# Will this change to a Trainium2 kernel pass its check?

The kernel runs 3 model parts in a row (w2v, aftf, olmo1) on the 8 cores of one Trainium2 chip. It is written with Tile and Bass and kept as a source tree under src/, which a build step joins into one file. The check builds it, runs it in the instruction-level simulator with the race detector on, and compares the outputs with a reference. The source before the change passes.

## The change

~~~diff
--- a/src/aftf/own.py
+++ b/src/aftf/own.py
@@ -26,7 +26,7 @@
         for block in self.w_o:
             block.done()
         return first
-    def second_norm(self):
+    def second_norm(self, fill):
         cols, wide = self.env.cols, [P, KT, OWN]
         load = tables.switch(self.env, tables.LOGEXP)
         self.norm.mean()
--- a/src/aftf/plan.py
+++ b/src/aftf/plan.py
@@ -13,47 +13,53 @@
         env = self.env
         env.cols.load(env, env.hold, 7, "rest", VECTORS + more_vectors, env.nc.sync)
         self.near = Near(env, side)
-    def enter(self, x, space, land):
+    def enter(self, x, space, land, w2v):
         env, self.x, self.space = self.env, x, space
         load = tables.switch(env, tables.LOGEXP)
         norm = own.first_norm(env, space, x)
         h = space.tile([P, KT, OWN], BF16, "aftf_h")
         self.mixed = space.tile([P, TOKENS], BF16, "aftf_mix")
         norm.mean()
-        norm.variance(load, then=tables.GELU)
+        w2v.turn_next()
+        norm.variance(load)
+        w2v.root()
+        tables.switch(env, tables.GELU)
         own.gather_norm(env, norm, h, land)
+        w2v.norm_rest()
         self.features = Features(env, space.over(), self.weights, land, self.near.turned)
     def keys(self):
         self.features.keys()
         self.env.stream.more(2, self.features.first)
         return self.features.first
-    def mix(self, land):
+    def mix(self, land, fill):
         f = self.features
         f.values()
         f.turn_keys()
+        fill(1)
         f.denominator()
         f.gates()
         f.turn_values()
+        fill(1)
         f.mix(self.mixed[:])
         self.env.links.scatter([(land[:], self.mixed[:])], "R p (S a) -> S p R a")
     def project(self, land):
         self.own = own.Own(self.env, self.space.over(), self.x, self.weights.w_o, land)
-        self.env.stream.more(2, self.own.project())
-    def second_norm(self, land):
-        self.own.second_norm()
+        self.env.stream.more(3, self.own.project())
+    def second_norm(self, land, fill):
+        self.own.second_norm(fill)
         self.env.links.gather_halves(land, self.own.h)
         self.shared = SharedMlp(self.env, self.own.space.over(), self.weights, land, self.env.cols["aftf_b_mup"])
     def mlp(self, land, fold, rest):
         env, m = self.env, self.shared
         m.biases()
-        fold.step(18)
-        env.stream.more(3, m.up())
-        fold.step(4)
+        fold.step(8)
+        env.stream.more(4, m.up())
+        fold.step(8)
         m.down()
         m.send(land)
         rest()
-        fold.step(20)
+        fold.step(24)
         y = env.hold.tile([P, KT, OWN], BF16, "y1")
-        env.stream.more(1, m.add_up(land, self.own.z, y))
+        env.stream.more(2, m.add_up(land, self.own.z, y))
         return y
 
--- a/src/common/mlp.py
+++ b/src/common/mlp.py
@@ -13,9 +13,9 @@
     return loads
 class Pass:
     LEAD = 2
-    def __init__(self, env, blocks, h, b_up, acc, banks, space, js=range(HID // BLOCK), cols=slice(None), release=True):
+    def __init__(self, env, blocks, h, b_up, acc, banks, space, js=range(HID // BLOCK), cols=slice(None), release=True, opens=True):
         n = cols.stop - cols.start
-        self.env, self.blocks, self.h, self.b_up, self.acc, self.cols, self.release = env, blocks, h, b_up, acc, cols, release
+        self.env, self.blocks, self.h, self.b_up, self.acc, self.cols, self.release, self.opens = env, blocks, h, b_up, acc, cols, release, opens
         self.tiles, self.at = [j * TILES + i for j in js for i in range(TILES)], 0
         name = f"mlp{cols.start}_{self.tiles[0]}"
         self.new_ups = lambda: [env.arena.bank(b, [P, n], F32, f"{name}_up{b}") for b in banks]
@@ -57,7 +57,7 @@
         self.touched += [self.blocks[2 * j + 1].slot, hid, *self.acc.held]
         wait(nc.tensor, self.act, self.gelu_at.get(n))
         for m in range(KT):
-            start = t == 0 and self.acc.opens_bank(m)
+            start = self.opens and t == 0 and self.acc.opens_bank(m)
             w = self.blocks[2 * j + 1].view[:, i, m * P : (m + 1) * P]
             last = nc.tensor.matmul(self.acc[m][:, self.cols], w, hid[:], start=start, stop=t == HID_TILES - 1, skip_group_check=True)
         self.pe.up(last)
--- a/src/common/norm.py
+++ b/src/common/norm.py
@@ -27,46 +27,50 @@
         names, self.taken = self.taken, []
         return {t: (minus[:, i : i + 1], rstd[:, i : i + 1]) for i, t in enumerate(names)}
 class FeatureNorm:
-    def __init__(self, env, space, bank, z, zb, eps, name, gain=None, bias=None):
+    def __init__(self, env, space, bank, z, zb, eps, name, gain=None, bias=None, kept=None):
         self.env, self.z, self.zb, self.eps, self.n, self.gain, self.bias = env, z, zb, eps, z.shape[2], gain, bias
-        wide = [P, KT, self.n]
+        kept, wide = kept or space, [P, KT, self.n]
         parts = 2 if self.n > P else 1
         self.parts = [slice(i * KT // parts, (i + 1) * KT // parts) for i in range(parts)]
-        self.c = space.tile(wide, F32, f"{name}_centred")
-        self.cg = self.c if gain is None else space.tile(wide, F32, f"{name}_gained")
+        self.c = kept.tile(wide, F32, f"{name}_centred")
         self.sq = space.tile(wide, BF16, f"{name}_square")
-        self.rstd = space.tile([P, self.n], F32, f"{name}_rstd")
+        self.rstd = kept.tile([P, self.n], F32, f"{name}_rstd")
         self.stat = lambda what: env.arena.bank(bank, [P, self.n], F32, f"{name}_{what}")
     def _average(self, x, what):
         out = self.stat(what)
         for k in range(KT):
             self.env.nc.tensor.matmul(out[:], self.env.consts.mean[:], x[:, k, :], start=k == 0, stop=k == KT - 1)
         return out
-    def _spread(self, row):
-        return row.unsqueeze(1).broadcast_to([P, KT // len(self.parts), self.n])
+    def _columns(self, column, half):
+        return column[:, half].unsqueeze(2).broadcast_to([P, KT // len(self.parts), self.n])
     def mean(self):
         nc, mean = self.env.nc, self._average(self.zb, "mean")
+        row = mean[:].unsqueeze(1).broadcast_to([P, KT // len(self.parts), self.n])
         for half in self.parts:
-            nc.vector.tensor_tensor(self.c[:, half, :], self.z[:, half, :], self._spread(mean[:]), ALU.subtract)
+            nc.vector.tensor_tensor(self.c[:, half, :], self.z[:, half, :], row, ALU.subtract)
             nc.scalar.activation(self.sq[:, half, :], self.c[:, half, :], ACT.Square)
+    def gained(self):
         for half in self.parts if self.gain is not None else ():
-            g = self.gain[:, half].unsqueeze(2).broadcast_to([P, KT // len(self.parts), self.n])
-            nc.vector.tensor_tensor(self.cg[:, half, :], self.c[:, half, :], g, ALU.mult)
-    def variance(self, load=None, then=None):
-        var = self._average(self.sq, "var")
-        first, last = inverse_std(self.env, self.rstd[:], var[:], self.eps)
+            self.env.nc.vector.tensor_tensor(self.c[:, half, :], self.c[:, half, :], self._columns(self.gain, half), ALU.mult)
+    def spread(self):
+        self.var = self._average(self.sq, "var")
+    def root(self, load=None, then=None):
+        first, last = inverse_std(self.env, self.rstd[:], self.var[:], self.eps)
         if load is not None:
             keep_behind(self.env, first, load)
         return tables.switch(self.env, then, behind=last) if then else None
+    def variance(self, load=None, then=None):
+        self.spread()
+        self.gained()
+        return self.root(load, then)
     def finish(self, out):
-        nc = self.env.nc
+        nc, row = self.env.nc, self.rstd[:].unsqueeze(1).broadcast_to([P, KT // len(self.parts), self.n])
         for half in self.parts:
-            nc.vector.tensor_tensor(out[:, half, :], self.cg[:, half, :], self._spread(self.rstd[:]), ALU.mult)
-        for k in range(KT if self.bias is not None else 0):
-            if k < KT // 2:
-                nc.scalar.activation(out[:, k, :], out[:, k, :], ACT.Identity, bias=self.bias[:, k : k + 1])
-            else:
-                nc.vector.tensor_scalar(out[:, k, :], out[:, k, :], self.bias[:, k : k + 1], None, ALU.add)
+            product = out if self.bias is None else self.c
+            last = nc.vector.tensor_tensor(product[:, half, :], self.c[:, half, :], row, ALU.mult)
+        for half in self.parts if self.bias is not None else ():
+            last = nc.vector.tensor_tensor(out[:, half, :], self.c[:, half, :], self._columns(self.bias, half), ALU.add)
+        return last
 def bias_through(env, bank, weights, shift, own, out, name):
     tiles = out.shape[1]
     ps = env.arena.bank(bank, [P, tiles], F32, f"{name}_ps")
--- a/src/common/project.py
+++ b/src/common/project.py
@@ -13,9 +13,9 @@
             m = slice(i * self.per, min((i + 1) * self.per, KT))
             if m.start < KT:
                 fn(bank[:, : m.stop - m.start, :], m)
-def project(env, acc, weights, act):
+def project(env, acc, weights, act, ms=range(KT)):
     first = None
-    for m in range(KT):
+    for m in ms:
         for k in range(KT):
             mm = env.nc.tensor.matmul(acc[m], weights(k)[:, m * P : (m + 1) * P], act(k), start=k == 0, stop=k == KT - 1)
             first = first or mm
--- a/src/olmo1/glu.py
+++ b/src/olmo1/glu.py
@@ -27,12 +27,12 @@
                 self._silu(i)
                 self._mult(i)
         return start
-    def rest(self):
+    def rest(self, tiles):
         env, nc = self.env, self.env.nc
         pe, act, dve = (env.counters[n] for n in ("pe", "act", "dve"))
         silu_at, mult_at = {}, {}
         with section(env, "glu", pe, act, dve) as done:
-            for i in range(2, HID_TILES):
+            for i in tiles:
                 wait(nc.tensor, act, silu_at.get(i - 2))
                 gate = pe.up(self._products(i, 0)[-1])
                 wait(nc.tensor, dve, mult_at.get(i - 2))
@@ -48,7 +48,7 @@
             free(done, pe, [*self.unit, *self.sides[0], *self.sides[1]])
             free(done, act, [*self.sides[0], *self.silus])
             free(done, dve, [*self.sides[1], *self.silus, self.hid])
-        for block in self.blocks:
+        for block in self.blocks[: tiles.stop]:
             block.done()
         return self.hid
 class Down:
--- a/src/olmo1/plan.py
+++ b/src/olmo1/plan.py
@@ -1,7 +1,7 @@
 from src.common.base import BF16, D, P
 from src.common.rows import to_rows
 from src.olmo1 import entry, finish, glu
-from src.olmo1.config import OWN, ROW_TILES, WIDTH
+from src.olmo1.config import HID_TILES, OWN, ROW_TILES, WIDTH
 from src.olmo1.fold import Fold
 from src.olmo1.loads import Weights, loads
 from src.w2v.config import NEXT_BYTES_AT, REST_BYTES
@@ -16,10 +16,8 @@
         entry.norm_gather(self.env, self.space, y1, land)
         self.rows = to_rows(self.env, self.space, 4, y1[:], OWN, "y1", copies=2)
     def hidden(self, land):
-        self.fold.step(10)
         self.products = glu.Hidden(self.env, self.space, self.weights.glu, land)
         first = self.products.first()
-        self.fold.step(12)
         self.env.stream.resume(first)
         return first
     def send_rows(self, lands, behind):
@@ -27,7 +25,9 @@
         parts = lands.y1.rearrange("(r t) d -> r t d", t=OWN)
         return self.env.links.to_first([(lambda r: parts[r], self.rows[:, 0:D])], behind)
     def first_half(self):
-        self.hid = self.products.rest()
+        for i in range(2, HID_TILES, 2):
+            self.fold.step(8)
+            self.hid = self.products.rest(range(i, i + 2))
         self.parts = [self.space.tile([P, WIDTH], BF16, f"part{t}") for t in range(ROW_TILES)]
         self.down = glu.Down(self.env, self.weights.down, self.hid)
         return self.down.first(self.parts[0])
--- a/src/schedule.py
+++ b/src/schedule.py
@@ -33,20 +33,19 @@
             aftf.near.exponentials()
             w2v.project(lands.mix)
             w2v.mlp()
-            aftf.enter(w2v.next_tokens(), w2v.space.over(), lands.h1)
-            w2v.fill(8)
-            w2v.turn_next()
+            aftf.enter(w2v.next_tokens(), w2v.space.over(), lands.h1, w2v)
+            w2v.fill(6)
             aftf.near.turn()
             aftf.features.biases()
             odd_sent = w2v.send_next(y0, aftf.keys())
-            aftf.mix(lands.mix1)
+            aftf.mix(lands.mix1, w2v.fill)
             env.links.arrive(odd_sent, [y0])
             w2v.fill(6)
             aftf.project(lands.mix1)
         with session(env, SecondLands(env, y0), 12) as lands:
             fold = olmo1.start_fold(aftf.own.space)
-            aftf.second_norm(lands.h2)
-            w2v.fill(8)
+            aftf.second_norm(lands.h2, w2v.fill)
+            w2v.fill(11)
             y1 = aftf.mlp(lands.share, fold, w2v.finish)
             olmo1.enter(y1, lands.unit)
             first = olmo1.hidden(lands.unit)
--- a/src/w2v/config.py
+++ b/src/w2v/config.py
@@ -17,6 +17,5 @@
 HEAD_ROWS = 1024
 REST_BYTES = 2 * 2048
 NEXT_BYTES_AT = 34 * 1024
-FULL = 2
 VECTORS = ["w2v_b_o", "w2v_g_m", "w2v_b_m", "w2v_b_up", "w2v_b_down"]
 
--- a/src/w2v/own.py
+++ b/src/w2v/own.py
@@ -1,7 +1,7 @@
 import concourse.bass as bass
-from src.common import tables
 from src.common.base import ALU, BF16, D, F32, KT, P
 from src.common.norm import FeatureNorm
+from src.common.order import wait_for
 from src.common.project import Accumulators, project
 from src.common.rows import from_rows
 from src.w2v.config import EPS, EVEN, HEAD_ROWS, ODD, OWN, TAIL
@@ -22,23 +22,23 @@
     for parity, at in ((0, TAIL), (1, TAIL + EVEN)):
         nc.vector.tensor_tensor(out[:, :, at : at + EVEN], ps[:, :, parity::2], b.unsqueeze(2).broadcast_to([P, KT, EVEN]), ALU.add)
     return out
-def out_project(env, w_o, own, res, z, zb):
-    nc = env.nc
-    acc = Accumulators(env, (0, 1, 2), OWN, "w2v_o_ps")
-    first = project(env, acc, lambda k: w_o[k // 4].view[:, k % 4, :], lambda k: own[:, k, :])
-    def add(ps, m):
-        nc.vector.tensor_tensor(z[:, m, :], ps, res[:, m, :], ALU.add)
-        nc.scalar.copy(zb[:, m, :], z[:, m, :])
-    acc.drain(add)
-    env.stream.resume(first)
-    for block in w_o:
-        block.done()
-def add_bias(env, z):
+class Part:
+    def __init__(self, env, w_o, mix, res, z, cols, banks, stat, space, kept, name):
+        n = cols.stop - cols.start
+        self.env, self.w_o, self.mix, self.z, self.res = env, w_o, mix, z[:, :, cols], res[:, :, cols]
+        self.cols, self.acc = cols, Accumulators(env, banks, n, f"{name}_o_ps")
+        self.zb = space.tile([P, KT, n], BF16, f"{name}_zb")
+        gain, bias = env.cols["w2v_g_m"], env.cols["w2v_b_m"]
+        self.norm = FeatureNorm(env, space, stat, self.z, self.zb, EPS, name, gain, bias, kept)
+    def project(self, ms=range(KT)):
+        return project(self.env, self.acc, lambda k: self.w_o[k // 4].view[:, k % 4, :], lambda k: self.mix[:, k, self.cols], ms)
+    def add(self):
+        nc = self.env.nc
+        self.acc.drain(lambda ps, m: nc.vector.tensor_tensor(self.z[:, m, :], ps, self.res[:, m, :], ALU.add))
+        nc.scalar.copy(self.zb[:], self.z)
+    def finish(self, h):
+        return self.norm.finish(h[:, :, self.cols])
+def add_bias(env, z, behind):
     bias = env.cols["w2v_b_down"]
-    env.nc.gpsimd.tensor_tensor(z[:], z[:], bias.unsqueeze(2).broadcast_to([P, KT, OWN]), ALU.add)
-def norm(env, space, z, zb, out):
-    fn = FeatureNorm(env, space, 3, z[:], zb, EPS, "w2v_fn", env.cols["w2v_g_m"], env.cols["w2v_b_m"])
-    fn.mean()
-    fn.variance(then=tables.GELU)
-    fn.finish(out)
+    wait_for(env, env.nc.gpsimd.tensor_tensor(z[:], z[:], bias.unsqueeze(2).broadcast_to([P, KT, OWN]), ALU.add), behind)
 
--- a/src/w2v/plan.py
+++ b/src/w2v/plan.py
@@ -1,12 +1,12 @@
+from src.common import tables
 from src.common.base import BF16, F32, KT, P
 from src.common.mlp import Pass
 from src.common.project import Accumulators
 from src.aftf.config import W2V_BYTES
 from src.w2v import output, own
 from src.w2v.attend import attend
-from src.w2v.config import FULL, NEXT, NEXT_BYTES_AT, OWN, REST, REST_BYTES, VECTORS
+from src.w2v.config import NEXT, NEXT_BYTES_AT, OWN, REST, REST_BYTES, VECTORS
 from src.w2v.loads import Weights, loads
-BLOCKS = 8
 ACC_BANKS = (5, 6, 7)
 class W2v:
     def __init__(self, env):
@@ -17,32 +17,52 @@
         def small_loads():
             env.cols.load(env, env.hold, 6, "w2v", VECTORS, env.nc.sync)
             more_loads()
-            self.rows = own.load_rows(env, side)
+            self.side = side.sub(4096)
+            self.rows = own.load_rows(env, self.side.over())
         attend(env, small_loads, land)
         env.cols.turn(env, "w2v")
     def project(self, land):
-        env, self.space = self.env, self.env.arena.space("work")
+        env, w_o, self.space = self.env, self.weights.w_o, self.env.arena.space("work")
         self.z = self.space.tile([P, KT, OWN], F32, "w2v_z")
         self.h = self.space.tile([P, KT, OWN], BF16, "w2v_h2")
         self.hids = [self.space.sub(1024) for _ in range(2)]
         scratch = self.space.over()
         assert scratch.at - env.arena.base["work"] == W2V_BYTES
-        zb = scratch.tile([P, KT, OWN], BF16, "w2v_zb")
         res = own.residual(env, scratch, *self.rows)
-        own.out_project(env, self.weights.w_o, land, res, self.z, zb)
-        self.hids.insert(0, scratch.sub(1536))
-        own.norm(env, scratch, self.z, zb, self.h)
+        ahead = own.Part(env, w_o, land, res, self.z, NEXT, (0,), 3, scratch, None, "w2v_next")
+        self.behind = own.Part(env, w_o, land, res, self.z, REST, (1, 2), 4, scratch, self.side.over(), "w2v_rest")
+        first = ahead.project()
+        ahead.add()
+        self.behind.project(range(0, KT // 2))
+        ahead.norm.mean()
+        self.behind.project(range(KT // 2, KT))
+        env.stream.resume(first)
+        for block in w_o:
+            block.done()
+        env.stream.pause()
+        ahead.norm.variance(then=tables.GELU)
+        self.normed = ahead.finish(self.h)
     def mlp(self):
         env, b_up = self.env, (self.env.cols.tiles["w2v"], self.env.cols["w2v_b_up"])
         self.acc = Accumulators(env, ACC_BANKS, OWN, "w2v_acc")
-        def part(js, cols, banks, i, release):
-            return Pass(env, self.weights.mlp, self.h, b_up, self.acc, banks, self.hids[i], js, cols, release)
-        part(range(0, FULL), slice(0, OWN), (0, 1, 2), 0, True).run()
-        own.add_bias(env, self.z)
-        part(range(FULL, BLOCKS), NEXT, (0, 1, 2), 1, False).run()
-        env.stream.pause()
-        self.rest = part(range(FULL, BLOCKS), REST, (0, 1), 2, True)
+        def part(cols, banks, i, ahead):
+            return Pass(env, self.weights.mlp, self.h, b_up, self.acc, banks, self.hids[i], cols=cols, release=not ahead, opens=ahead)
+        ahead, norm = part(NEXT, (0, 3), 0, True), self.behind.norm
+        ahead.step(4)
+        self.behind.add()
+        ahead.step(4)
+        norm.mean()
+        ahead.step(4)
+        norm.spread()
+        norm.gained()
+        own.add_bias(env, self.z, self.normed)
+        ahead.run()
+        self.rest = part(REST, (0, 1), 1, False)
         output.add_up(env, self.acc, self.z, self.y, NEXT)
+    def root(self):
+        self.behind.norm.root()
+    def norm_rest(self):
+        self.behind.finish(self.h)
     def next_tokens(self):
         return self.y[:, :, NEXT]
     def fill(self, count):
~~~

## Review

The diff adds the flag opens to Pass in src/common/mlp.py and gives the REST pass opens=False while the NEXT pass opens the accumulator banks. Which semaphores, waits and start flags does Pass set, and which banks and hid tiles does it hold and release?

~~~text
$ cat -n src/common/mlp.py | sed -n '1,80p'
1	from src.common.base import ACT, BF16, F32, KT, P
2	from src.common.section import free, section, wait
3	from src.common.stream import row_tiles
4	HID = 4096
5	BLOCK = 512
6	TILES = BLOCK // P
7	HID_TILES = HID // P
8	def mlp_loads(w_up, w_down):
9	    up, down, loads = row_tiles(w_up), row_tiles(w_down), []
10	    for j in range(HID // BLOCK):
11	        loads.append(up[:, :, j * BLOCK : (j + 1) * BLOCK])
12	        loads.append(down[:, j * TILES : (j + 1) * TILES, :])
13	    return loads
14	class Pass:
15	    LEAD = 2
16	    def __init__(self, env, blocks, h, b_up, acc, banks, space, js=range(HID // BLOCK), cols=slice(None), release=True):
17	        n = cols.stop - cols.start
18	        self.env, self.blocks, self.h, self.b_up, self.acc, self.cols, self.release = env, blocks, h, b_up, acc, cols, release
19	        self.tiles, self.at = [j * TILES + i for j in js for i in range(TILES)], 0
20	        name = f"mlp{cols.start}_{self.tiles[0]}"
21	        self.new_ups = lambda: [env.arena.bank(b, [P, n], F32, f"{name}_up{b}") for b in banks]
22	        self.hids = [space.tile([P, n], BF16, f"{name}_hid{i}") for i in range(self.LEAD + 2)]
23	        self.pe, self.act = env.counters["pe"], env.counters["act"]
24	    def left(self):
25	        return len(self.tiles) + self.LEAD - self.at
26	    def run(self):
27	        self.step(self.left())
28	    def step(self, count):
29	        steps, over = range(self.at, self.at + min(count, self.left())), []
30	        self.at += len(steps)
31	        self.gelu_at, self.touched, self.gelus = {}, [], []
32	        self.ups = self.new_ups()
33	        with section(self.env, "mlp", self.pe, self.act) as done:
34	            for n in steps:
35	                if n < len(self.tiles):
36	                    self._up(n)
37	                if n >= self.LEAD:
38	                    over += self._down(done, n - self.LEAD)
39	            free(done, self.pe, [t for t in self.touched if not any(t is b.slot for b in over)])
40	            free(done, self.act, self.gelus)
41	        for block in over:
42	            block.done()
43	    def _up(self, n):
44	        nc, t, ps, hid = self.env.nc, self.tiles[n], self.ups[n % len(self.ups)], self.hids[n % len(self.hids)]
45	        (j, i), act = divmod(t, TILES), self.h[:, :, self.cols]
46	        self.touched += [self.blocks[2 * j].slot, self.h, ps]
47	        self.gelus += [ps, hid, self.b_up[0]]
48	        wait(nc.tensor, self.act, self.gelu_at.get(n - len(self.ups)))
49	        for k in range(KT):
50	            w = self.blocks[2 * j].view[:, k, i * P : (i + 1) * P]
51	            last = nc.tensor.matmul(ps[:], w, act[:, k, :], start=k == 0, stop=k == KT - 1)
52	        wait(nc.scalar, self.pe, self.pe.up(last))
53	        self.gelu_at[n] = self.act.up(nc.scalar.activation(hid[:], ps[:], ACT.Gelu_apprx_tanh, bias=self.b_up[1][:, t : t + 1]))
54	    def _down(self, done, n):
55	        nc, t, hid = self.env.nc, self.tiles[n], self.hids[n % len(self.hids)]
56	        j, i = divmod(t, TILES)
57	        self.touched += [self.blocks[2 * j + 1].slot, hid, *self.acc.held]
58	        wait(nc.tensor, self.act, self.gelu_at.get(n))
59	        for m in range(KT):
60	            start = t == 0 and self.acc.opens_bank(m)
61	            w = self.blocks[2 * j + 1].view[:, i, m * P : (m + 1) * P]
62	            last = nc.tensor.matmul(self.acc[m][:, self.cols], w, hid[:], start=start, stop=t == HID_TILES - 1, skip_group_check=True)
63	        self.pe.up(last)
64	        if not (self.release and i == TILES - 1):
65	            return []
66	        pair = self.blocks[2 * j : 2 * j + 2]
67	        free(done, self.pe, [b.slot for b in pair if any(t is b.slot for t in self.touched)])
68	        return pair
~~~

The lines show that Pass releases a block pair only with release set, in step through block.done, and that the start of the down products falls only on t == 0 (line 60). The changed NEXT pass thus keeps all its pairs until REST. How do the stream's slots, done, pause, resume and more work in src/common/stream.py, which line 3 imports, and can done be repeated as the glu hunk does?

~~~text
$ cat -n src/common/stream.py | sed -n '1,80p'
1	from src.common.arena import SLOTS
2	from src.common.base import P
3	from src.common.order import wait_for
4	SLOT = 4096
5	class Block:
6	    def __init__(self, stream, srcs):
7	        self.stream, self.srcs, self.views, self.slot, self.over = stream, srcs, None, None, False
8	        assert all(s.shape[0] == P for s in srcs) and sum(s.shape[1] * s.shape[2] for s in srcs) <= SLOT
9	    @property
10	    def view(self):
11	        (one,) = self.views
12	        return one
13	    def done(self):
14	        self.stream.release(self)
15	def fetch(env, sem, tile, transfers, queue=None, behind=None):
16	    with env.tc.tile_critical(name="fetch", done={(sem, 16 * len(transfers)): [tile]}):
17	        wait_for(env, env.tc.active_crit_inst, behind)
18	        for dst, src in transfers:
19	            (queue or env.nc.sync).dma_start(dst, src).then_inc(sem, 16)
20	class Stream:
21	    def __init__(self, env, slots):
22	        self.env, self.slots, self.blocks, self.loaded, self.freed = env, slots, [], 0, 0
23	        self.sems = [env.tc.alloc_semaphore(f"slot{i}") for i in range(SLOTS)]
24	        self.gate, self.paused, self.lent = None, True, 0
25	    def lend(self):
26	        self.lent += 1
27	        return self.sems[SLOTS - self.lent]
28	    def plan(self, loads):
29	        new = [Block(self, src if isinstance(src, list) else [src]) for src in loads]
30	        self.blocks += new
31	        return new
32	    def fill(self, upto):
33	        while self.loaded < min(upto, len(self.blocks)):
34	            block = self.blocks[self.loaded]
35	            slot, at, block.views = self.slots(), 0, []
36	            block.slot = slot
37	            for src in block.srcs:
38	                _, k, n = src.shape
39	                block.views.append(slot[:, at : at + k * n].rearrange("p (k n) -> p k n", k=k))
40	                at += k * n
41	            fetch(self.env, self.sems[self.loaded % SLOTS], slot, list(zip(block.views, block.srcs)), behind=self.gate)
42	            self.loaded += 1
43	    def release(self, block):
44	        block.over = True
45	        while self.freed < len(self.blocks) and self.blocks[self.freed].over:
46	            self.freed += 1
47	        if not self.paused:
48	            self.fill(self.freed + SLOTS)
49	    def pause(self):
50	        self.paused = True
51	    def more(self, count, gate):
52	        self.gate = gate
53	        assert self.loaded + count <= self.freed + SLOTS
54	        self.fill(self.loaded + count)
55	    def resume(self, gate):
56	        self.paused, self.gate = False, gate
57	        self.fill(self.freed + SLOTS)
58	def row_tiles(w):
59	    return w[:, :].rearrange("(k p) n -> p k n", p=P)
60	def row_runs(w):
61	    return w[:, :].rearrange("(p k) n -> p k n", p=P)
~~~

Release sets over on the block, so a repeated done is harmless, and the lines show fill loading up to freed plus SLOTS with an assert in more. A block that is not loaded has no view. How many SLOTS does src/common/arena.py give, named at line 1, and how do its spaces (sub, over) and banks place tiles?

~~~text
$ cat -n src/common/arena.py | sed -n '1,80p'
1	from math import prod
2	from concourse import mybir
3	from src.common.base import KIB
4	SLOT_BYTES = 8 * KIB
5	SLOTS = 17
6	ZONES = dict(hold=11 * KIB, lands=24 * KIB + 512, work=36 * KIB, ring=SLOTS * SLOT_BYTES)
7	SIDE = 12 * KIB
8	LIMIT = 207 * KIB + 768
9	ALIGN = 32
10	BANK_BYTES = 2 * KIB
11	class Arena:
12	    def __init__(self, stack, tc):
13	        assert sum(ZONES.values()) <= LIMIT, sum(ZONES.values())
14	        self.sbuf = stack.enter_context(tc.sbuf_pool(name="arena", bufs=1))
15	        self.psum = stack.enter_context(tc.psum_pool(name="banks", bufs=1))
16	        self.base, at = {}, 0
17	        for name, size in ZONES.items():
18	            self.base[name] = at
19	            at += size
20	    @staticmethod
21	    def base_of_slot(n):
22	        return n * SLOT_BYTES
23	    def space(self, zone, skip=0, size=None):
24	        end = self.base[zone] + (ZONES[zone] if size is None else skip + size)
25	        assert end <= self.base[zone] + ZONES[zone]
26	        return Space(self, zone, self.base[zone] + skip, end)
27	    def bank(self, number, shape, dtype, name):
28	        assert number * BANK_BYTES + prod(shape[1:]) * mybir.dt.size(dtype) <= 8 * BANK_BYTES
29	        return self.psum.tile(shape, dtype, name=name, offset=number * BANK_BYTES)
30	    def banks(self, numbers, shape, dtype, name):
31	        return Turns(lambda i: self.bank(numbers[i % len(numbers)], shape, dtype, name))
32	class Turns:
33	    def __init__(self, make):
34	        self.make, self.count = make, 0
35	    def __call__(self):
36	        self.count += 1
37	        return self.make(self.count - 1)
38	class Space:
39	    def __init__(self, arena, zone, at, end):
40	        self.arena, self.zone, self.at, self.end = arena, zone, at, end
41	    def _take(self, shape, dtype):
42	        at, size = self.at, prod(shape[1:]) * mybir.dt.size(dtype)
43	        self.at += -(-size // ALIGN) * ALIGN
44	        assert self.at <= self.end, f"{self.zone}: {self.at - self.end} bytes too many"
45	        return at
46	    def tile(self, shape, dtype, name):
47	        return self.arena.sbuf.tile(shape, dtype, name=name, offset=self._take(shape, dtype))
48	    def turns(self, n, shape, dtype, name):
49	        places = [self._take(shape, dtype) for _ in range(n)]
50	        return Turns(lambda i: self.arena.sbuf.tile(shape, dtype, name=name, offset=places[i % n]))
51	    def sub(self, size):
52	        at = self.at
53	        self.at += -(-size // ALIGN) * ALIGN
54	        assert self.at <= self.end
55	        return Space(self.arena, self.zone, at, self.at)
56	    def over(self):
57	        return Space(self.arena, self.zone, self.at, self.end)
~~~

src/common/arena.py gives SLOTS = 17 and bare offsets: sub carves bytes off, over reuses those left, and bank places at number times BANK_BYTES. Where does src/schedule.py, from the diff, create side and the stream's slots, and in what order do fills, mlp, entry and mix stand?

~~~text
$ cat -n src/schedule.py | sed -n '1,70p'
1	from contextlib import ExitStack
2	from src.aftf.plan import Aftf
3	from src.common.arena import SIDE, SLOTS, Arena
4	from src.common.base import BF16, D, ENG, P
5	from src.common.columns import Columns
6	from src.common.consts import Consts
7	from src.common.env import Env
8	from src.common.exchange import session
9	from src.common.lands import FirstLands, SecondLands
10	from src.common.section import Counter
11	from src.common.stream import SLOT, Stream
12	from src.olmo1 import config as olmo1_config
13	from src.olmo1.plan import Olmo1
14	from src.w2v.plan import W2v
15	def begin(stack, tc, ins, outs):
16	    env = Env(tc, tc.nc, ins, outs)
17	    env.arena = Arena(stack, tc)
18	    env.hold = env.arena.space("hold")
19	    stack.enter_context(tc.manual_schedule(engines={ENG.PE, ENG.SP, ENG.Activation, ENG.DVE}))
20	    env.consts, env.cols = Consts(env), Columns()
21	    env.counters = {engine: Counter(env, engine) for engine in ("pe", "act", "dve")}
22	    env.stream = Stream(env, env.arena.space("ring").turns(SLOTS, [P, SLOT], BF16, "slot"))
23	    return env
24	def run(tc, ins, outs):
25	    with ExitStack() as stack:
26	        env = begin(stack, tc, ins, outs)
27	        w2v, aftf, olmo1 = W2v(env), Aftf(env), Olmo1(env)
28	        y0 = env.nc.dram_tensor("land_y0", [1280, D], BF16)[:, :]
29	        with session(env, FirstLands(env, y0), 4) as lands:
30	            side = env.arena.space("lands", skip=SIDE)
31	            w2v.attend(lands.mix, side, lambda: aftf.small_loads(side, olmo1_config.VECTORS))
32	            env.cols.turn(env, "rest")
33	            aftf.near.exponentials()
34	            w2v.project(lands.mix)
35	            w2v.mlp()
36	            aftf.enter(w2v.next_tokens(), w2v.space.over(), lands.h1)
37	            w2v.fill(8)
38	            w2v.turn_next()
39	            aftf.near.turn()
40	            aftf.features.biases()
41	            odd_sent = w2v.send_next(y0, aftf.keys())
42	            aftf.mix(lands.mix1)
43	            env.links.arrive(odd_sent, [y0])
44	            w2v.fill(6)
45	            aftf.project(lands.mix1)
46	        with session(env, SecondLands(env, y0), 12) as lands:
47	            fold = olmo1.start_fold(aftf.own.space)
48	            aftf.second_norm(lands.h2)
49	            w2v.fill(8)
50	            y1 = aftf.mlp(lands.share, fold, w2v.finish)
51	            olmo1.enter(y1, lands.unit)
52	            first = olmo1.hidden(lands.unit)
53	            rest_sent = w2v.send_rest(y0, first)
54	            y1_sent = olmo1.send_rows(lands, first)
55	            last = olmo1.first_half()
56	            env.links.store(outs[0][:, :], y0, rest_sent, behind=last)
57	            env.links.store(outs[1][:, :], lands.y1, y1_sent, behind=last)
58	            olmo1.second_half(lands)
~~~

src/schedule.py places side in zone lands behind SIDE and keeps PE, SP, Activation and DVE in program order (line 19). The diff keeps w2v_rest_centred and w2v_rest_rstd in side until norm_rest, after gather_norm into lands.h1. Which bytes do the landing areas in src/common/lands.py, imported at line 9, occupy?

~~~text
$ cat -n src/common/lands.py | sed -n '1,60p'
1	from src.common.base import BF16, CORES, D, KT, P
2	def halves(space, name):
3	    return [space.tile([P, CORES, KT // 2, 64], BF16, f"{name}{i}") for i in range(2)]
4	class FirstLands:
5	    def __init__(self, env, y0):
6	        space = env.arena.space("lands")
7	        self.mix = space.tile([P, CORES, 160], BF16, "land_mix")
8	        self.h1 = space.tile([P, CORES, KT, 64], BF16, "land_h1")
9	        self.mix1 = space.tile([P, CORES, 64], BF16, "land_mix1")
10	        self.y0 = y0
11	    def all(self):
12	        return [*(t[:] for t in (self.mix, self.h1, self.mix1)), self.y0]
13	class SecondLands:
14	    def __init__(self, env, y0):
15	        nc, space = env.nc, env.arena.space("lands")
16	        self.h2 = halves(space, "land_h2")
17	        self.share = [space.tile([P, CORES, KT // 2 * 64], BF16, f"land_part{i}") for i in range(2)]
18	        self.unit = halves(space, "land_unit")
19	        self.y2 = [t[:].rearrange("p r k t -> p r (k t)") for t in self.h2]
20	        self.y0 = y0
21	        self.y1 = nc.dram_tensor("land_y1", [512, D], BF16)[:, :]
22	        self.res = nc.dram_tensor("land_res", [512, 256], BF16)[:, :]
23	    def all(self):
24	        return [*(t[:] for t in (*self.h2, *self.unit, *self.share)), self.y0, self.y1, self.res]
~~~

In src/common/lands.py mix, h1 and mix1 take 2560 + 8192 + 1024 = 11776 bytes, below SIDE = 12288, so gather_norm into h1 misses side. Next hazard: the diff moves fills into aftf.mix and keeps bank 4 until root. Which banks are placed where in src/, and where does the stream plan blocks?

~~~text
$ grep -rnE 'arena\.banks?\(|Accumulators\(|FeatureNorm\(|stream\.(plan|more|resume|pause|lend)|^(FULL|OWN|EVEN|TAIL|REST|NEXT|HID_TILES) *=' src
src/olmo1/config.py:6:HID_TILES = HID // P
src/olmo1/config.py:7:OWN = 64
src/olmo1/plan.py:10:        self.env, self.weights = env, Weights(env.stream.plan(loads(env.ins)))
src/olmo1/plan.py:23:        self.env.stream.resume(first)
src/olmo1/finish.py:11:    ps = env.arena.bank(4 + t, [P, OUT], F32, "share_ps")
src/olmo1/glu.py:9:        self.sides = [[env.arena.bank(2 * side + i, [P, TOKENS], F32, f"glu_ps{side}{i}") for i in range(2)] for side in range(2)]
src/olmo1/glu.py:64:        return [self.env.arena.bank(4 * (1 - t) + c, [P, BANK], F32, "down_ps") for c in range(WIDTH // BANK)]
src/olmo1/entry.py:7:    norm = FeatureNorm(env, space, 3, y1[:], y1, EPS, "olmo_fn")
src/common/norm.py:39:        self.stat = lambda what: env.arena.bank(bank, [P, self.n], F32, f"{name}_{what}")
src/common/norm.py:72:    ps = env.arena.bank(bank, [P, tiles], F32, f"{name}_ps")
src/common/warm.py:5:    ps = env.arena.bank(bank, [P, BANK], F32, "warm_ps")
src/common/mlp.py:7:HID_TILES = HID // P
src/common/mlp.py:21:        self.new_ups = lambda: [env.arena.bank(b, [P, n], F32, f"{name}_up{b}") for b in banks]
src/common/project.py:6:        self.held = [env.arena.bank(b, [P, self.per, n], F32, f"{name}{i}") for i, b in enumerate(numbers)]
src/common/rows.py:4:    ps = env.arena.bank(bank, [tokens, KT, P], BF16, f"{name}_ps")
src/common/rows.py:12:    ps = env.arena.bank(bank, [P, KT, tokens], BF16, f"{name}_ps")
src/common/columns.py:21:        ps = env.arena.bank(bank, [P, total], BF16, f"turn_{group}")
src/aftf/config.py:4:OWN = 64
src/aftf/config.py:6:HID_TILES = 4
src/aftf/near.py:22:            ps = self.env.arena.bank(3 + r % 2, [P, TILES, P], BF16, "near_turn")
src/aftf/mlp.py:11:        self.ups = [env.arena.bank(i, [P, TOKENS], F32, f"aftf_up_ps{i}") for i in range(HID_TILES)]
src/aftf/mlp.py:33:        banks = [env.arena.bank(b, [P, TOKENS], F32, f"aftf_down_ps{b}") for b in range(HID_TILES)]
src/aftf/mlp.py:54:        nc, ps, first = self.env.nc, self.env.arena.bank(4, [P, 2, KT // 2 * OWN], F32, "aftf_sum_ps"), None
src/aftf/plan.py:11:        self.env, self.weights = env, Weights(env.stream.plan(loads(env.ins)))
src/aftf/plan.py:28:        self.env.stream.more(2, self.features.first)
src/aftf/plan.py:41:        self.env.stream.more(2, self.own.project())
src/aftf/plan.py:50:        env.stream.more(3, m.up())
src/aftf/plan.py:57:        env.stream.more(1, m.add_up(land, self.own.z, y))
src/aftf/own.py:7:    return FeatureNorm(env, space, 3, x, x, EPS, "aftf_fn", env.cols["aftf_g_a"])
src/aftf/own.py:19:        self.norm = FeatureNorm(env, space, 4, self.z[:], self.zb, EPS, "aftf_fn2", cols["aftf_g_m"])
src/aftf/own.py:22:        acc = Accumulators(self.env, (3,), OWN, "aftf_o_ps")
src/aftf/features.py:19:        ps = self.env.arena.bank(bank, [P, TOKENS], F32, f"aftf_proj{j}")
src/aftf/features.py:41:        ps = self.env.arena.bank(bank, [P, TILES, P], BF16, f"{name}_turn")
src/aftf/features.py:52:        acc = self.env.arena.bank(bank, [P, TOKENS], F32, f"{name}_ps")
src/w2v/mixing.py:14:        self.ps = env.arena.banks((0,), [P, HEADS, BANK], F32, "exp_ps")
src/w2v/mixing.py:15:        self.sum = env.arena.banks((4,), [P, HEADS, E + 1], F32, "mix_ps")
src/w2v/mixing.py:16:        self.turn_ps = env.arena.banks((5,), [P, P], BF16, "mix_turn")
src/w2v/mixing.py:26:        self.ps = self.env.arena.banks((2, 0), [P, HEADS, BANK], F32, "exp_ps")
src/w2v/mixing.py:27:        self.sum = self.env.arena.banks((4, 6), [P, HEADS, E + 1], F32, "mix_ps")
src/w2v/mixing.py:28:        self.turn_ps = self.env.arena.banks((5, 7), [P, P], BF16, "mix_turn")
(60 lines in all)
~~~

The list shows FeatureNorm of aftf_fn in bank 3 and near_turn in banks 3 and 4; it was cut at 40 of 60 lines. The REST pass takes ups from banks (0, 1), and the diff puts fill(1) after turn_keys and turn_values. Which banks does src/aftf/features.py, found by that list, hold across those two places?

~~~text
$ cat -n src/aftf/features.py | sed -n '1,80p'
1	from src.common.base import ACT, ALU, AX, BF16, F32, KT, P
2	from src.common.norm import bias_through
3	from src.aftf.config import TILES, TOKENS
4	class Features:
5	    def __init__(self, env, space, weights, h, near_t):
6	        self.env, self.weights, self.h, self.near_t, self.first = env, weights, h, near_t, None
7	        flat = [P, TOKENS]
8	        self.heavy, self.held = space.tile(flat, BF16, "heavy"), space.tile(flat, BF16, "heavy_v")
9	        self.gate, self.gated, self.inv = (space.tile(flat, F32, n) for n in ("gate", "gated", "den_inv"))
10	        self.rows = {n: space.tile([P, TILES, P], BF16, f"{n}_rows") for n in ("num", "den")}
11	        self.columns = {n: space.tile([P, 1], F32, n) for n in ("k_top", "k_shift", "half_bq")}
12	    def biases(self):
13	        env, kvq = self.env, self.weights.kvq.views
14	        shift = env.hold.tile([P, KT], BF16, "aftf_shift_a")
15	        env.nc.vector.tensor_copy(shift[:], env.cols["aftf_b_a"])
16	        self.bias = env.hold.tile([P, 3], F32, "kvq_bias")
17	        bias_through(env, 4, lambda j, k: kvq[j][:, k, :], shift, env.cols["aftf_b_k", 3], self.bias[:], "kvq_bias")
18	    def _project(self, j, bank):
19	        ps = self.env.arena.bank(bank, [P, TOKENS], F32, f"aftf_proj{j}")
20	        for k in range(KT):
21	            mm = self.env.nc.tensor.matmul(ps[:], self.weights.kvq.views[j][:, k, :], self.h[:, :, k, :], start=k == 0, stop=k == KT - 1)
22	            self.first = self.first or mm
23	        return ps
24	    def keys(self):
25	        nc, b, ps = self.env.nc, self.bias[:, 0:1], self._project(0, 3)
26	        top, shift = self.columns["k_top"], self.columns["k_shift"]
27	        nc.vector.tensor_reduce(top[:], ps[:], axis=AX.X, op=ALU.max)
28	        nc.vector.tensor_tensor(top[:], top[:], b, ALU.add)
29	        nc.vector.tensor_tensor(shift[:], b, top[:], ALU.subtract)
30	        nc.scalar.activation(self.heavy[:], ps[:], ACT.Exp, bias=shift[:])
31	    def values(self):
32	        ps = self._project(1, 2)
33	        self.env.nc.vector.scalar_tensor_tensor(self.held[:], ps[:], self.bias[:, 1:2], self.heavy[:], ALU.add, ALU.mult)
34	    def gates(self):
35	        nc, ps, half = self.env.nc, self._project(2, 3), self.columns["half_bq"]
36	        nc.gpsimd.tensor_scalar(half[:], self.bias[:, 2:3], 0.5, None, ALU.mult)
37	        nc.scalar.activation(self.gate[:], ps[:], ACT.Tanh, bias=half[:], scale=0.5)
38	        nc.gpsimd.tensor_scalar(self.gate[:], self.gate[:], 1.0, 0.5, ALU.add, ALU.mult)
39	        self.weights.kvq.done()
40	    def _turn(self, x, name, bank):
41	        ps = self.env.arena.bank(bank, [P, TILES, P], BF16, f"{name}_turn")
42	        for t in range(TILES):
43	            self.env.nc.tensor.transpose(ps[:, t, :], x[:, t * P : (t + 1) * P], self.env.consts.identity[:])
44	        return ps
45	    def turn_keys(self):
46	        den = self._turn(self.heavy, "den", 4)
47	        self.env.nc.vector.tensor_copy(self.rows["den"][:], den[:])
48	    def turn_values(self):
49	        num = self._turn(self.held, "num", 2)
50	        self.env.nc.scalar.copy(self.rows["num"][:], num[:])
51	    def _sum(self, name, bank):
52	        acc = self.env.arena.bank(bank, [P, TOKENS], F32, f"{name}_ps")
53	        for r in range(TILES):
54	            c = slice(r * P, TOKENS)
55	            rows, near = self.rows[name][:, r, :], self.near_t[:, r, c]
56	            self.env.nc.tensor.matmul(acc[:, c], rows, near, start=r == 0, stop=r == TILES - 1, skip_group_check=True)
57	        return acc
58	    def denominator(self):
59	        self.env.nc.vector.reciprocal(self.inv[:], self._sum("den", 4)[:])
60	    def mix(self, out):
61	        nc, num = self.env.nc, self._sum("num", 2)
62	        nc.vector.tensor_tensor(self.gated[:], num[:], self.gate[:], ALU.mult)
63	        nc.vector.tensor_tensor(out, self.gated[:], self.inv[:], ALU.mult)
~~~

Features stays in banks 2, 3 and 4, so the REST pass's ups in banks 0 and 1 meet no Features bank in those lines. The diff changes the counts given to more. Which blocks, in what order, do the Weights classes plan?

~~~text
$ grep -rnE 'row_tiles\(|row_runs\(|mlp_loads\(|def loads|loads (\+)?=|loads\.append|return \[\*|blocks\[|iter\(blocks|self\.(w_o|kvq|glu|down|mlp|up|ups|shared|qkv)(, self\.\w+)* = |HID(_TILES)? =' src
src/olmo1/config.py:5:HID = 1024
src/olmo1/config.py:6:HID_TILES = HID // P
src/olmo1/plan.py:32:        self.down = glu.Down(self.env, self.weights.down, self.hid)
src/olmo1/fold.py:11:            w, part = self.blocks[b].view, self.second()
src/olmo1/glu.py:11:        w, c = self.blocks[i // 2 * 2 + side].view, slice((i % 2) * P, (i % 2) * P + P)
src/olmo1/glu.py:47:                    free(done, pe, [b.slot for b in self.blocks[i - 1 : i + 1]])
src/olmo1/glu.py:60:            w = self.blocks[i // 2].view[:, i % 2, cols]
src/olmo1/loads.py:3:def loads(ins):
src/olmo1/loads.py:4:    gate, up, down = (row_tiles(ins[f"olmo1_w_{n}"]) for n in ("gate", "up", "down"))
src/olmo1/loads.py:13:        self.glu, self.down = blocks[:n], blocks[n:]
src/common/stream.py:34:            block = self.blocks[self.loaded]
src/common/stream.py:45:        while self.freed < len(self.blocks) and self.blocks[self.freed].over:
src/common/stream.py:58:def row_tiles(w):
src/common/stream.py:60:def row_runs(w):
src/common/mlp.py:4:HID = 4096
src/common/mlp.py:7:HID_TILES = HID // P
src/common/mlp.py:8:def mlp_loads(w_up, w_down):
src/common/mlp.py:9:    up, down, loads = row_tiles(w_up), row_tiles(w_down), []
src/common/mlp.py:11:        loads.append(up[:, :, j * BLOCK : (j + 1) * BLOCK])
src/common/mlp.py:12:        loads.append(down[:, j * TILES : (j + 1) * TILES, :])
src/common/mlp.py:32:        self.ups = self.new_ups()
src/common/mlp.py:46:        self.touched += [self.blocks[2 * j].slot, self.h, ps]
src/common/mlp.py:50:            w = self.blocks[2 * j].view[:, k, i * P : (i + 1) * P]
src/common/mlp.py:57:        self.touched += [self.blocks[2 * j + 1].slot, hid, *self.acc.held]
src/common/mlp.py:61:            w = self.blocks[2 * j + 1].view[:, i, m * P : (m + 1) * P]
src/common/mlp.py:66:        pair = self.blocks[2 * j : 2 * j + 2]
src/common/lands.py:12:        return [*(t[:] for t in (self.mix, self.h1, self.mix1)), self.y0]
src/common/lands.py:24:        return [*(t[:] for t in (*self.h2, *self.unit, *self.share)), self.y0, self.y1, self.res]
src/aftf/config.py:6:HID_TILES = 4
src/aftf/mlp.py:11:        self.ups = [env.arena.bank(i, [P, TOKENS], F32, f"aftf_up_ps{i}") for i in range(HID_TILES)]
src/aftf/plan.py:45:        self.shared = SharedMlp(self.env, self.own.space.over(), self.weights, land, self.env.cols["aftf_b_mup"])
src/aftf/own.py:13:        self.env, self.space, self.w_o, self.own = env, space, w_o, mix
src/aftf/loads.py:2:def loads(ins):
src/aftf/loads.py:3:    qkv = [row_tiles(ins[f"aftf_w_{n}"]) for n in "kvq"]
src/aftf/loads.py:4:    w_o = row_tiles(ins["aftf_w_o"])
src/aftf/loads.py:5:    return [qkv, w_o[:, 0:4, :], w_o[:, 4:8, :], row_tiles(ins["aftf_w_mup"]), row_tiles(ins["aftf_w_mdown"])]
src/aftf/loads.py:8:        self.kvq, self.w_o, self.up, self.down = blocks[0], blocks[1:3], blocks[3], blocks[4]
src/w2v/loads.py:3:def loads(ins):
src/w2v/loads.py:4:    w_o = row_tiles(ins["w2v_w_o"])
src/w2v/loads.py:5:    return [w_o[:, 0:4, :], w_o[:, 4:8, :], *mlp_loads(ins["w2v_w_up"], ins["w2v_w_down"])]
(43 lines in all)
~~~

Planned order is w_o 0-1, w2v mlp 2-17, kvq 18, aftf w_o 19-20, mup 21, mdown 22, then olmo1; src/olmo1/fold.py line 11 reads a block view itself. The diff delays fold steps into the glu loop. Which blocks does each step touch, on which engine, with what tiles and waits?

~~~text
$ cat -n src/olmo1/fold.py | sed -n '1,60p'
1	from src.common.base import ACT, ALU, BF16, KT, P
2	from src.olmo1.config import PAIR
3	class Fold:
4	    def __init__(self, env, space, blocks):
5	        self.env, self.blocks = env, blocks
6	        self.units = [(b, k) for b in range(len(blocks)) for k in range(KT)]
7	        self.second = space.turns(4, [P, PAIR], BF16, "fold_second")
8	    def step(self, count):
9	        nc, g = self.env.nc, self.env.cols["olmo1_g_m"]
10	        for b, k in self.units[:count]:
11	            w, part = self.blocks[b].view, self.second()
12	            nc.scalar.activation(part[:], w[:, KT + k, :], ACT.Copy, scale=g[:, KT + k : KT + k + 1])
13	            nc.vector.scalar_tensor_tensor(w[:, k, :], w[:, k, :], g[:, k : k + 1], part[:], ALU.mult, ALU.add)
14	        del self.units[:count]
~~~

Fold works unit (b, k) of the glu blocks in place on scalar and vector; 8 + 8 + 24 steps fold blocks 0 to 4 before first, then one block per loop turn. Each step also takes a fold_second tile. Where do that space, olmo1's space and the w2v rows lie, and which banks do the turns use?

~~~text
$ grep -rnE 'to_rows\(|from_rows\(|NEXT_BYTES_AT|REST_BYTES|W2V_BYTES|def (fill|turn_next|load_rows|add_up|start_fold|finish)\(|self\.rest\b|side\.tile\(|arena\.space\(|Fold\(|add_up\(|self\.own\.space|near_turned|PAIR =' src
src/olmo1/config.py:11:PAIR = 2 * P
src/olmo1/plan.py:7:from src.w2v.config import NEXT_BYTES_AT, REST_BYTES
src/olmo1/plan.py:11:    def start_fold(self, space):
src/olmo1/plan.py:12:        self.fold = Fold(self.env, space, self.weights.glu)
src/olmo1/plan.py:15:        self.space = self.env.arena.space("work", skip=REST_BYTES, size=NEXT_BYTES_AT - REST_BYTES)
src/olmo1/plan.py:17:        self.rows = to_rows(self.env, self.space, 4, y1[:], OWN, "y1", copies=2)
src/schedule.py:18:    env.hold = env.arena.space("hold")
src/schedule.py:22:    env.stream = Stream(env, env.arena.space("ring").turns(SLOTS, [P, SLOT], BF16, "slot"))
src/schedule.py:30:            side = env.arena.space("lands", skip=SIDE)
src/common/norm.py:61:    def finish(self, out):
src/common/stream.py:32:    def fill(self, upto):
src/common/lands.py:6:        space = env.arena.space("lands")
src/common/lands.py:15:        nc, space = env.nc, env.arena.space("lands")
src/common/rows.py:2:def to_rows(env, space, bank, y, tokens, name, copies=1):
src/common/rows.py:11:def from_rows(env, bank, x, tokens, name):
src/aftf/config.py:7:W2V_BYTES = 9728
src/aftf/mlp.py:4:from src.aftf.config import HID_TILES, OWN, TOKENS, W2V_BYTES
src/aftf/mlp.py:9:        work = env.arena.space("work", skip=W2V_BYTES)
src/aftf/mlp.py:53:    def add_up(self, lands, z, y):
src/aftf/plan.py:45:        self.shared = SharedMlp(self.env, self.own.space.over(), self.weights, land, self.env.cols["aftf_b_mup"])
src/aftf/plan.py:57:        env.stream.more(1, m.add_up(land, self.own.z, y))
src/w2v/config.py:18:REST_BYTES = 2 * 2048
src/w2v/config.py:19:NEXT_BYTES_AT = 34 * 1024
src/w2v/output.py:4:def add_up(env, acc, z, y, cols):
src/w2v/output.py:6:def turn_next(env, space, y):
src/w2v/output.py:7:    return to_rows(env, space, 2, y[:, :, NEXT], ODD, "y0_odd")
src/w2v/output.py:9:    return to_rows(env, space, 6, y[:, :, TAIL : REST.stop], EVEN, "y0_even"), to_rows(env, space, 7, y[:, :, 0:TAIL], TAIL, "y0_tail")
src/w2v/plan.py:4:from src.aftf.config import W2V_BYTES
src/w2v/plan.py:7:from src.w2v.config import FULL, NEXT, NEXT_BYTES_AT, OWN, REST, REST_BYTES, VECTORS
src/w2v/plan.py:24:        env, self.space = self.env, self.env.arena.space("work")
src/w2v/plan.py:29:        assert scratch.at - env.arena.base["work"] == W2V_BYTES
src/w2v/plan.py:44:        self.rest = part(range(FULL, BLOCKS), REST, (0, 1), 2, True)
src/w2v/plan.py:45:        output.add_up(env, self.acc, self.z, self.y, NEXT)
src/w2v/plan.py:48:    def fill(self, count):
src/w2v/plan.py:49:        self.rest.step(count)
src/w2v/plan.py:50:    def finish(self):
src/w2v/plan.py:51:        self.rest.run()
src/w2v/plan.py:52:        output.add_up(self.env, self.acc, self.z, self.y, REST)
src/w2v/plan.py:53:        self.rest_rows = output.turn_rest(self.env, self.env.arena.space("work", size=REST_BYTES), self.y)
src/w2v/plan.py:54:    def turn_next(self):
(45 lines in all)
~~~

fold_second lies in aftf.own.space, src/aftf/mlp.py line 9 starts afresh at W2V_BYTES = 9728, and turn_next takes bank 2, clear of w2v_rest_var in bank 4. The diff drops the gained tile of FeatureNorm, so own.space begins lower. Which tiles, with which shapes, fix the offsets of fold_second, SharedMlp and olmo1's tiles?

~~~text
$ grep -rnE '(space|work|self\.space)\.(tile|turns|sub)\(|wide\b.*= |shape = |TOKENS = |WIDTH = ' src
src/olmo1/config.py:2:TOKENS = 256
src/olmo1/config.py:4:WIDTH = 2048
src/olmo1/plan.py:31:        self.parts = [self.space.tile([P, WIDTH], BF16, f"part{t}") for t in range(ROW_TILES)]
src/olmo1/fold.py:7:        self.second = space.turns(4, [P, PAIR], BF16, "fold_second")
src/olmo1/finish.py:5:    res = space.tile([P, ROW_TILES, OUT], BF16, "olmo_res")
src/olmo1/glu.py:7:        self.hid = space.tile([P, HID_TILES, TOKENS], BF16, "olmo_hid")
src/olmo1/glu.py:8:        self.silus = [space.tile([P, TOKENS], F32, f"silu{i}") for i in range(2)]
src/olmo1/entry.py:6:    unit = space.tile([P, KT, OWN], BF16, "olmo_unit")
src/common/norm.py:11:        self.stats = space.turns(turns, [P, 2, stats], F32, "row_stats")
src/common/norm.py:12:        self.mv = space.turns(turns, [P, most, aggr], F32, "row_mv")
src/common/norm.py:13:        self.minus = space.turns(turns, [P, most], F32, "row_minus")
src/common/norm.py:14:        self.rstd = space.turns(turns, [P, most], F32, "row_rstd")
src/common/norm.py:32:        wide = [P, KT, self.n]
src/common/norm.py:35:        self.c = space.tile(wide, F32, f"{name}_centred")
src/common/norm.py:36:        self.cg = self.c if gain is None else space.tile(wide, F32, f"{name}_gained")
src/common/norm.py:37:        self.sq = space.tile(wide, BF16, f"{name}_square")
src/common/norm.py:38:        self.rstd = space.tile([P, self.n], F32, f"{name}_rstd")
src/common/mlp.py:22:        self.hids = [space.tile([P, n], BF16, f"{name}_hid{i}") for i in range(self.LEAD + 2)]
src/common/lands.py:3:    return [space.tile([P, CORES, KT // 2, 64], BF16, f"{name}{i}") for i in range(2)]
src/common/lands.py:7:        self.mix = space.tile([P, CORES, 160], BF16, "land_mix")
src/common/lands.py:8:        self.h1 = space.tile([P, CORES, KT, 64], BF16, "land_h1")
src/common/lands.py:9:        self.mix1 = space.tile([P, CORES, 64], BF16, "land_mix1")
src/common/lands.py:17:        self.share = [space.tile([P, CORES, KT // 2 * 64], BF16, f"land_part{i}") for i in range(2)]
src/common/rows.py:7:    out = space.tile([tokens, copies * D], BF16, f"{name}_rows")
src/common/consts.py:7:        self.identity = space.tile([P, P], BF16, "identity")
src/common/consts.py:9:        self.mean = space.tile([P, P], BF16, "mean_matrix")
src/common/consts.py:13:            self.eps[e] = space.tile([P, 1], F32, f"eps{e}")
src/common/columns.py:11:        stage = space.tile([total, P], BF16, f"rows_{group}")
src/aftf/config.py:2:TOKENS = 512
src/aftf/near.py:7:        self.pos = space.tile([P, TILES, TOKENS], BF16, "pos")
src/aftf/near.py:8:        self.rows = space.tile([P, TILES, TOKENS], BF16, "near_rows")
src/aftf/near.py:9:        self.top = space.tile([P, TILES], F32, "pos_top")
src/aftf/mlp.py:8:        self.hid = space.tile([P, HID_TILES, TOKENS], BF16, "aftf_hid")
src/aftf/mlp.py:10:        self.parts = [work.tile([P, CORES, KT // 2, OWN], BF16, f"aftf_part{i}") for i in range(2)]
src/aftf/plan.py:20:        h = space.tile([P, KT, OWN], BF16, "aftf_h")
src/aftf/plan.py:21:        self.mixed = space.tile([P, TOKENS], BF16, "aftf_mix")
src/aftf/own.py:14:        wide = [P, KT, OWN]
src/aftf/own.py:15:        self.res, self.z = space.tile(wide, F32, "aftf_res"), space.tile(wide, F32, "aftf_z")
src/aftf/own.py:16:        self.zb, self.h = space.tile(wide, BF16, "aftf_zb"), space.tile(wide, BF16, "aftf_h2")
src/aftf/own.py:30:        cols, wide = self.env.cols, [P, KT, OWN]
(65 lines in all)
~~~

With KT = 8 and OWN = 64, aftf_part fills 9728 to 17920. Without the gained tile Own starts at 9728 + 2048 + 1024 + 256 + 1024 + 1024 = 15104, so aftf_z takes 17152 to 19200 and meets aftf_part1; before, it began at 19200. How does Tile treat a live tile that a later tile overlaps?

~~~text
$ grep -rnE '[Oo]verlap|[Dd]eadlock|stale|releas(e|ed|es) .*(tile|slot|alloc)|(tile|slot|alloc).* releas|use.after|another t(ile|ensor)' docs
(library or docs, not printed)
~~~

docs/trainium-docs/programming-models/02-tile.md line 48 lets tiles placed with offset= overlap and holds back a tile's first write for the tiles written before it on the same bytes; the wait is likely for their release. So aftf_part1 would wait for aftf_z, whose reader add_up follows the exchange of the parts. Does the check end in that cycle?

## Verdict

1. FeatureNorm loses its gained tile (norm.py:36), 8 x 64 x 4 = 2048 bytes in first_norm (own.py:7), so the space after it moves down.
2. Before: Own started at 9728 + 2048 + 2048 + 1024 + 256 + 1024 + 1024 = 17152, with aftf_res to 19200 and aftf_z from 19200. SharedMlp starts work at W2V_BYTES (mlp.py:9); two 4096-byte aftf_part tiles end at 17920, below aftf_z.
3. Now Own starts at 15104 and aftf_z takes 17152 to 19200. aftf_part1 takes 13824 to 17920: 768 bytes shared.
4. plan.py passes own.z to add_up after m.down and m.send. aftf_part1's first write likely waits for aftf_z's release (02-tile.md:48), aftf_z's release waits for add_up, and add_up likely needs the sent parts: a cycle. The bodies of down, send and add_up were not read.
5. Stream: loaded + count against freed + 17 gives 21 <= 21, 24 <= 25 and 28 <= 29 at the first three more calls of src/aftf/plan.py (stream.py:53), so those asserts hold.
6. Features uses banks 2 to 4, turn_next bank 2 and aftf_fn bank 3; fill's ups use 0 and 1, and none of these takes w2v_rest_var's bank 4 before root.
7. The tiles of FirstLands end at 11776, below SIDE. Fold reaches each glu block before its use.
8. Open: start=False for REST columns opened by NEXT. The cycle weighs most.

Forecast: deadlock.

## The check

~~~text
tile_stack_w2v_aftf_olmo1.py: 44 modules, 1566 lines
E   concourse.bass_interp.DeadlockException: Deadlock detected!
E   Tile aftf_part1_2939 (needed by I-6192, InstRemoteWaitInc from src/common/section.py:14) is waiting for a slot of tag 'offset=50176 bytes=4096 bufs=1 align_bytes=32' of pool 'arena' (bufs=1); live tiles on the bytes of that tag's free slots: aftf_z_2809.
E   If tiles on the same bytes must be live at the same time, give one of them other bytes, for example with offset= or a larger ring window.
Core 0 deadlocked waiting for tile slot aftf_part1_2939 (space=SB, bytes=524288, tag=Some("offset=50176 bytes=4096 bufs=1 align_bytes=32_arena_95")) in I-6192
(cores stuck: [0]; every core's waits and its program are in check.log)
1 failed
~~~

## Finding the cause

The check ended in the cycle: aftf_part1 needs a slot on the bytes of the live aftf_z, at offset 50176 = 36352 + 13824 with 36352 = (11 + 24) x 1024 + 512 for hold and lands. In what order does src/aftf/own.py lay out its tiles, and which are still used after second_norm?

~~~text
$ cat -n src/aftf/own.py | sed -n '1,50p'
1	from src.common import tables
2	from src.common.base import ALU, BF16, F32, KT, P
3	from src.common.norm import FeatureNorm
4	from src.common.project import Accumulators, project
5	from src.aftf.config import EPS, OWN
6	def first_norm(env, space, x):
7	    return FeatureNorm(env, space, 3, x, x, EPS, "aftf_fn", env.cols["aftf_g_a"])
8	def gather_norm(env, norm, h, land):
9	    norm.finish(h)
10	    env.links.gather([(land[:].rearrange("p r k t -> p r (k t)"), h[:].rearrange("p k t -> p (k t)"))], "R p f -> S p R f")
11	class Own:
12	    def __init__(self, env, space, x, w_o, mix):
13	        self.env, self.space, self.w_o, self.own = env, space, w_o, mix
14	        wide = [P, KT, OWN]
15	        self.res, self.z = space.tile(wide, F32, "aftf_res"), space.tile(wide, F32, "aftf_z")
16	        self.zb, self.h = space.tile(wide, BF16, "aftf_zb"), space.tile(wide, BF16, "aftf_h2")
17	        env.nc.gpsimd.tensor_tensor(self.res[:], x, env.cols["aftf_b_o"].unsqueeze(2).broadcast_to(wide), ALU.add)
18	        cols = env.cols
19	        self.norm = FeatureNorm(env, space, 4, self.z[:], self.zb, EPS, "aftf_fn2", cols["aftf_g_m"])
20	    def project(self):
21	        nc = self.env.nc
22	        acc = Accumulators(self.env, (3,), OWN, "aftf_o_ps")
23	        first = project(self.env, acc, lambda k: self.w_o[k // 4].view[:, k % 4, :], lambda k: self.own[:, k, :])
24	        acc.drain(lambda ps, m: nc.vector.tensor_tensor(self.z[:, m, :], ps, self.res[:, m, :], ALU.add))
25	        nc.scalar.copy(self.zb[:], self.z[:])
26	        for block in self.w_o:
27	            block.done()
28	        return first
29	    def second_norm(self, fill):
30	        cols, wide = self.env.cols, [P, KT, OWN]
31	        load = tables.switch(self.env, tables.LOGEXP)
32	        self.norm.mean()
33	        self.norm.variance(load, then=tables.GELU)
34	        self.norm.finish(self.h)
35	        self.env.nc.gpsimd.tensor_tensor(self.z[:], self.z[:], cols["aftf_b_mdown"].unsqueeze(2).broadcast_to(wide), ALU.add)
~~~

The deadlock message names aftf_part1 and aftf_z, and src/aftf/mlp.py line 10 places the parts. Where in that file are aftf_part0 and aftf_part1 first written, where is z read in add_up, and which other tiles does SharedMlp place in work or in own.space?

~~~text
$ cat -n src/aftf/mlp.py | sed -n '1,65p'
1	from src.common.base import ACT, ALU, BF16, CORES, F32, KT, P
2	from src.common.norm import bias_through
3	from src.common.section import free, section, wait
4	from src.aftf.config import HID_TILES, OWN, TOKENS, W2V_BYTES
5	class SharedMlp:
6	    def __init__(self, env, space, weights, h, b_up):
7	        self.env, self.weights, self.h, self.b_up = env, weights, h, b_up
8	        self.hid = space.tile([P, HID_TILES, TOKENS], BF16, "aftf_hid")
9	        work = env.arena.space("work", skip=W2V_BYTES)
10	        self.parts = [work.tile([P, CORES, KT // 2, OWN], BF16, f"aftf_part{i}") for i in range(2)]
11	        self.ups = [env.arena.bank(i, [P, TOKENS], F32, f"aftf_up_ps{i}") for i in range(HID_TILES)]
12	    def biases(self):
13	        env, up = self.env, self.weights.up.view
14	        shift = env.hold.tile([P, KT], BF16, "aftf_shift_m")
15	        env.nc.vector.tensor_copy(shift[:], env.cols["aftf_b_m"])
16	        self.bias = env.hold.tile([P, HID_TILES], F32, "aftf_up_bias")
17	        bias_through(env, 4, lambda i, k: up[:, k, i * P : (i + 1) * P], shift, self.b_up, self.bias[:], "aftf_up_bias")
18	    def up(self):
19	        nc, up, first = self.env.nc, self.weights.up.view, None
20	        for half in range(2):
21	            for i, ps in enumerate(self.ups):
22	                for k in range(half * KT // 2, (half + 1) * KT // 2):
23	                    act = self.h[half][:, :, k % (KT // 2), :]
24	                    mm = nc.tensor.matmul(ps[:], up[:, k, i * P : (i + 1) * P], act, start=k == 0, stop=k == KT - 1, skip_group_check=True)
25	                    first = first or mm
26	                if half:
27	                    nc.scalar.activation(self.hid[:, i, :], ps[:], ACT.Gelu_apprx_tanh, bias=self.bias[:, i : i + 1])
28	        self.weights.up.done()
29	        return first
30	    def down(self):
31	        env, nc, weights = self.env, self.env.nc, self.weights.down
32	        pe, act = env.counters["pe"], env.counters["act"]
33	        banks = [env.arena.bank(b, [P, TOKENS], F32, f"aftf_down_ps{b}") for b in range(HID_TILES)]
34	        emptied = {}
35	        with section(env, "aftf_down", pe, act) as done:
36	            for m in range(KT):
37	                ps, (half, at) = banks[m % len(banks)], divmod(m, KT // 2)
38	                wait(nc.tensor, act, emptied.get(m - len(banks)))
39	                for i in range(HID_TILES):
40	                    w = weights.view[:, i, m * P : (m + 1) * P]
41	                    last = nc.tensor.matmul(ps[:], w, self.hid[:, i, :], start=i == 0, stop=i == HID_TILES - 1)
42	                wait(nc.scalar, pe, pe.up(last))
43	                copy = nc.scalar.copy(self.parts[half][:, :, at, :], ps[:].rearrange("p (s t) -> p s t", t=OWN))
44	                emptied[m] = act.up(copy)
45	                if at == KT // 2 - 1:
46	                    free(done, act, [self.parts[half]])
47	            free(done, pe, [self.hid, weights.slot, *banks])
48	            free(done, act, banks)
49	        weights.done()
50	    def send(self, lands):
51	        flat = "p s m t -> p s (m t)"
52	        self.env.links.scatter([(land[:], part[:].rearrange(flat)) for land, part in zip(lands, self.parts)], "R p S a -> S p R a")
53	    def add_up(self, lands, z, y):
54	        nc, ps, first = self.env.nc, self.env.arena.bank(4, [P, 2, KT // 2 * OWN], F32, "aftf_sum_ps"), None
55	        for half, land in enumerate(lands):
56	            for r in range(CORES):
57	                mm = nc.tensor.matmul(ps[:, half], self.env.consts.identity[:], land[:, r, :], start=r == 0, stop=r == CORES - 1)
58	                first = first or mm
59	        nc.vector.tensor_tensor(y[:].rearrange("p m t -> p (m t)"), ps[:].rearrange("p h c -> p (h c)"), z[:].rearrange("p m t -> p (m t)"), ALU.add)
60	        return first
~~~

src/aftf/own.py lines 15-16 lay out res, z, zb and h; aftf_zb's listed reader is the norm, while aftf_z is read at src/aftf/mlp.py line 59, after line 43 wrote aftf_part1. Does moving aftf_zb ahead of aftf_z, so that aftf_z starts at 18176, past 17920, remove the slot cycle?

The build stops with aftf_part1 waiting for a slot at offset 50176 while aftf_z is live on those bytes. That offset is 13824 in zone work, which starts at 36352; aftf_part1 ends at 17920. The change removes the gained tile of FeatureNorm in src/common/norm.py, 2048 bytes in first_norm, so Own begins at 15104 and aftf_z at 17152 instead of 19200. SharedMlp still places its parts from W2V_BYTES (src/aftf/mlp.py lines 9-10). Line 43 writes aftf_part1 and line 52 scatters the parts. Line 59 reads aftf_z only after the sums over the landed shares. Thus aftf_part1 waits for aftf_z's release, whose last reader stands behind the exchange of aftf_part1.

~~~diff
--- a/src/aftf/own.py
+++ b/src/aftf/own.py
@@ -12,8 +12,8 @@
     def __init__(self, env, space, x, w_o, mix):
         self.env, self.space, self.w_o, self.own = env, space, w_o, mix
         wide = [P, KT, OWN]
-        self.res, self.z = space.tile(wide, F32, "aftf_res"), space.tile(wide, F32, "aftf_z")
-        self.zb, self.h = space.tile(wide, BF16, "aftf_zb"), space.tile(wide, BF16, "aftf_h2")
+        self.res, self.zb = space.tile(wide, F32, "aftf_res"), space.tile(wide, BF16, "aftf_zb")
+        self.z, self.h = space.tile(wide, F32, "aftf_z"), space.tile(wide, BF16, "aftf_h2")
         env.nc.gpsimd.tensor_tensor(self.res[:], x, env.cols["aftf_b_o"].unsqueeze(2).broadcast_to(wide), ALU.add)
         cols = env.cols
         self.norm = FeatureNorm(env, space, 4, self.z[:], self.zb, EPS, "aftf_fn2", cols["aftf_g_m"])
~~~

The slot cycle should go: aftf_z takes 18176 to 20224, and the parts meet aftf_res and aftf_zb, whose readers stand before the parts are written. The build then likely completes and the outputs likely match the reference, with the start flag of the REST columns as the remaining doubt.

~~~text
tile_stack_w2v_aftf_olmo1.py: 44 modules, 1566 lines
Relative error of output 0 in the simulator: 3.322e-03
Relative error of output 1 in the simulator: 4.330e-03
Relative error of output 2 in the simulator: 5.382e-03
1 passed
~~~

## Why

The change drops FeatureNorm's gained tile (src/common/norm.py), 2048 bytes in first_norm, so Own in src/aftf/own.py starts lower and aftf_z takes bytes 17152 to 19200 of zone work. SharedMlp (src/aftf/mlp.py) still places its parts from 9728, so aftf_part1 ends at 17920. By 02-tile.md, a tile placed with offset= gets its first write only after the last use of the tiles written before it on the same bytes. The build stopped with aftf_part1 waiting for the live aftf_z; add_up reads aftf_z after summing the landed shares, which send scatters from the parts. The passing run differs only in the places of aftf_zb and aftf_z.

Where aftf_z, still to be read by add_up, began past aftf_part1's end (at 19200 or 18176), the kernel built; where it began at 17152, the build deadlocked.

Read before the verdict: src/common/mlp.py:1-80, src/common/stream.py:1-80, src/common/arena.py:1-80, src/schedule.py:1-70, src/common/lands.py:1-60, src/aftf/features.py:1-80, src/olmo1/fold.py:1-60.
